# Will this change to a Trainium2 kernel pass its check?

The kernel runs 3 model parts in a row (beit, qwen317, starcoder3) on the 8 cores of one Trainium2 chip. It is written with Tile and Bass and kept as a source tree under src/, which a build step joins into one file. The check builds it, runs it in the instruction-level simulator with the race detector on, and compares the outputs with a reference. The source before the change passes.

## The change

~~~diff
--- a/src/beit/mlp.py
+++ b/src/beit/mlp.py
@@ -60,7 +60,8 @@
     exchange.scatter(k, x, tiles_of(k, "bgot", tiles), tiles_of(k, "bpart", tiles))
 def leave(k, at, x_in, tiles):
     t, n, o = k.t, at.n, own(k, tiles)
-    k.nc.tensor.wait_ge(k.s.got[x_in], 16)
+    for x in x_in:
+        k.nc.tensor.wait_ge(k.s.got[x], 16)
     sums = fold(k, n, [tiles_of(k, "bgot", (m,))[:, 0, :] for m in tiles], 8)
     return residual.add(k, at._replace(n=n + 1), n, sums, "ls_m", o.start, o.stop, t.by[:, o, :])
 
--- a/src/qwen317/tokens.py
+++ b/src/qwen317/tokens.py
@@ -2,13 +2,12 @@
 from src.common.matmul import fold
 from src.common.types import OP
 from src.qwen317.plan import vec
-def arrive(k, at, m, x, y):
+def arrive(k, at, x, y):
     nc, s, t = k.nc, k.s, k.t
-    own = slice(16 * m, 16 * m + 16)
-    at = norm.rms_finish(k, at, y, None, 1024, 0, t.qzs[:, own, :])
+    at = norm.rms_finish(k, at, y, None, 1024, 0, t.qzs[:])
     nc.gpsimd.wait_ge(s.nd, at.dve)
-    exchange.gather(k, x, spread(t.qz[:])[:, m:m + 1], t.qzs[:, own, :].rearrange("p (m t) c -> p m (t c)", t=16))
-    nc.vector.tensor_copy(t.qx[:, own, :].rearrange("p t (h j) -> p t h j", h=2), y.unsqueeze(2).to_broadcast([128, 16, 2, 8])).then_inc(s.nd, 1)
+    exchange.gather(k, x, spread(t.qz[:]), t.qzs[:].rearrange("p (m t) c -> p m (t c)", t=16))
+    nc.vector.tensor_copy(t.qx[:].rearrange("p t (h j) -> p t h j", h=2), y.unsqueeze(2).to_broadcast([128, 32, 2, 8])).then_inc(s.nd, 1)
     return at._replace(dve=at.dve + 1)
 def enter_sum(k, at, m, x):
     nc, s, t, n = k.nc, k.s, k.t, at.n
--- a/src/schedule.py
+++ b/src/schedule.py
@@ -23,8 +23,8 @@
             begin(k)
             at = beit_front(k)
             at = beit_handover(k, at)
-            at, parts = qwen_attention(k, at)
-            at, y0 = qwen_mlp(k, at, parts)
+            at, attention_done, y0 = qwen_attention(k, at)
+            at = qwen_mlp(k, at, attention_done)
             star_mlp(k, at, y0)
             finish(k)
         for i in range(2):
@@ -35,7 +35,7 @@
 def finish(k):
     nc, s = k.nc, k.s
     for x in range(33):
-        if x != 4:
+        if x not in (7, 9):
             nc.gpsimd.wait_ge(s.sent[x], 16)
     for c in range(2):
         nc.gpsimd.wait_ge(s.credit_sent[c], 16)
@@ -63,8 +63,8 @@
     stream.issue(k, qwen.loads(k, 0))
     stream.issue(k, beit.mlp_loads(k))
     stream.issue(k, qwen.loads(k, 1))
-    stream.issue(k, qwen.loads(k, 2, (s.got[9], 16)))
-    stream.issue(k, qwen.loads(k, 3))
+    stream.issue(k, qwen.loads(k, 2, (s.got[3], 16)))
+    stream.issue(k, qwen.loads(k, 3, (s.got[8], 16)))
 def beit_front(k):
     nc, s, t = k.nc, k.s, k.t
     at, turned = b_qkv.run(k, At())
@@ -95,26 +95,35 @@
     warm(k, at.n, 3)
     nc.tensor.wait_ge(s.vec2, b_qkv.VEC2)
     at = b_mlp.enter_center(k, at, rest)
+    warm(k, at.n, 2)
     made.append(at.n)
     at = b_mlp.up(k, at, 3, 3)
+    at = b_mlp.enter_finish(k, at, 4, rest)
     b_mlp.activate(k, 0, made[0])
-    at = mlp_down(k, at, 3, 0, made[0], 0)
-    b_mlp.send(k, 5, (3,), (at.w - 1,))
-    at = b_mlp.enter_finish(k, at, 7, rest)
     made.append(at.n)
     at = b_mlp.up(k, at, 4, 3)
     b_mlp.activate(k, 1, made[1])
-    at = mlp_down(k, at, 4, 1, made[1], 1)
-    b_mlp.send(k, 6, (4,), (at.w - 1,))
+    for i, m in enumerate(last):
+        at = mlp_down(k, at, m, i, made[i], i)
+        b_mlp.send(k, 5 + i, (m,), (at.w - 1,))
     merge(k, w, 8, range(3, 8))
-    norm.table(k)
-    for m in range(2):
-        y = t.by[:, 48 + 16 * m:64 + 16 * m, :]
-        warm(k, at.n, 3)
-        at = b_mlp.leave(k, at, 5 + m, (3 + m,))
-        at = norm.rms_sum(k, at, y)
-        warm(k, at.n, 3)
-        at = q_tok.arrive(k, at, m, 8 + m, y)
+    for m in (0, 1):
+        made.append(at.n)
+        at = b_mlp.up(k, at, m, 4)
+        b_mlp.activate(k, 2 + m, made[2 + m])
+    y = t.by[:, 48:, :]
+    norm.table(k)
+    at = b_mlp.leave(k, at, (5, 6), last)
+    at = norm.rms_sum(k, at, y)
+    at = mlp_down(k, at, 0, 2, made[2], 2)
+    at = q_tok.arrive(k, at, 8, y)
+    made.append(at.n)
+    at = b_mlp.up(k, at, 2, 4)
+    b_mlp.activate(k, 4, made[4])
+    for i, m in ((3, 1), (4, 2)):
+        at = mlp_down(k, at, m, i, made[i], 2)
+    b_mlp.send(k, 12, rest, range(at.w - 3, at.w))
+    norm.table(k)
     return at
 def mlp_down(k, at, m, i, made, sent):
     n = at.n
@@ -122,7 +131,7 @@
     return b_mlp.down(k, at, m, i, n, sent)
 def qwen_attention(k, at):
     nc, s, t = k.nc, k.s, k.t
-    u, n0 = at.soft, []
+    u = at.soft
     at = q_qkv.product(k, at, 0, 8)
     at = q_qkv.rotate(k, at, 0)
     for m in range(2):
@@ -130,52 +139,33 @@
         at = q_qkv.turn(k, at, m)
         at = q_attn.score(k, at, m, n)
         if m == 0:
-            at = q_qkv.product(k, at, 1, 9)
+            at = q_qkv.product(k, at, 1, 8)
             at = q_qkv.rotate(k, at, 1)
             for eng in (nc.scalar, nc.vector):
                 for x in (5, 6):
                     eng.wait_ge(s.sent[x], 16)
         at = q_attn.mix(k, at, m, u + 2 * m)
         at = q_attn.project(k, at, m, at.n - 1, 10 + m)
-    attention_done, ups = (s.pw, 2 * at.w), []
+    done = (s.pw, 2 * at.w)
+    at = b_mlp.leave(k, at, (12,), (0, 1, 2))
+    by_done = (s.nd, at.dve)
     for m in range(2):
-        ups.append(at.n)
-        at = b_mlp.up(k, at, m, 7)
-    at = q_tok.enter_sum(k, at, 0, 10)
-    warm(k, at.n, 2)
-    at = q_tok.enter_finish(k, at, 0, 13)
-    b_mlp.activate(k, 2, ups[0])
-    b_mlp.activate(k, 3, ups[1])
-    ups.append(at.n)
-    at = b_mlp.up(k, at, 2, 7)
-    first = at.n
-    at = mlp_down(k, at, 0, 2, ups[0], 2)
-    b_mlp.activate(k, 4, ups[2], first)
-    at = q_tok.enter_sum(k, at, 1, 11)
-    at = mlp_down(k, at, 1, 3, ups[1], 2)
-    norm.table(k)
-    at = q_tok.enter_finish(k, at, 1, 14)
-    at = mlp_down(k, at, 2, 4, ups[2], 2)
-    b_mlp.send(k, 12, (0, 1, 2), range(at.w - 3, at.w))
-    return at, (attention_done, (s.pw, 2 * at.w))
-def publish(k, x, y, out, ends):
-    for n in ends:
-        k.nc.gpsimd.wait_ge(k.s.fn[n % 4], n // 4 + 1)
-    exchange.gather_rows(k, x, y[:, :].rearrange("(m r p) f -> m r p f", p=16, r=8), out)
-def qwen_mlp(k, at, parts):
-    nc, s, t = k.nc, k.s, k.t
-    attention_done, beit_done = parts
+        warm(k, at.n, 2)
+        at = q_tok.enter_sum(k, at, m, 10 + m)
+        warm(k, at.n, 2)
+        at = q_tok.enter_finish(k, at, m, 13 + m)
+    at = rows(k, at, t.by[:], t.brows[:], by_done, (by_act, by_act))
+    return at, done, (at.n - 2, at.n - 1)
+def qwen_mlp(k, at, attention_done):
+    nc, s, t = k.nc, k.s, k.t
     stream.issue(k, qwen.loads(k, 4, attention_done))
     stream.issue(k, star.loads(k, 0, ()))
-    stream.issue(k, star.loads(k, 1, (beit_done,)))
+    stream.issue(k, star.loads(k, 1, ()))
     w = at.w
     for i in range(2):
         for h in range(2):
             q_mlp.block(k, w + i, w, 0, i, h, 13)
     at = at._replace(w=w + 2)
-    at = b_mlp.leave(k, at, 12, (0, 1, 2))
-    at = rows(k, at, t.by[:], t.brows[:], (s.nd, at.dve), (by_dve, by_act))
-    y0 = (at.n - 2, at.n - 1)
     at = q_mlp.down(k, at, 0, w + 1, 10)
     q_attn.send(k, 15, 0, (at.w - 2, at.w - 1))
     w = at.w
@@ -195,7 +185,11 @@
     q_attn.send(k, 16, 1, (at.w - 2, at.w - 1))
     nc.gpsimd.wait_ge(s.pw, 2 * at.w)
     exchange.grant(k, 1)
-    return at, y0
+    return at
+def publish(k, x, y, out, ends):
+    for n in ends:
+        k.nc.gpsimd.wait_ge(k.s.fn[n % 4], n // 4 + 1)
+    exchange.gather_rows(k, x, y[:, :].rearrange("(m r p) f -> m r p f", p=16, r=8), out)
 def star_mlp(k, at, y0):
     nc, s, t = k.nc, k.s, k.t
     publish(k, 19, k.y[0], t.brows[:], y0)
~~~

## Review

No result precedes this one. The change reorders the schedule of the BEiT, Qwen and star parts, moves semaphore indices of exchanges and changes a queue gate. What does the unchanged src/schedule.py do on its first 80 lines, and which exchange index does each send, wait and load gate use?

~~~text
$ cat -n src/schedule.py | sed -n '1,80p'
1	from types import SimpleNamespace
2	from src.beit import attention as b_attn, mlp as b_mlp, plan as beit, qkv as b_qkv, residual as b_res
3	from src.common import arena, consts, exchange, norm, sems, stream, vectors
4	from src.common.evac import by_act, by_dve
5	from src.common.gains import merge, scale
6	from src.common.rows import rows
7	from src.common.stream import landed
8	from src.common.types import At, BF, F32
9	from src.common.warm import warm
10	from src.qwen317 import attention as q_attn, mlp as q_mlp, plan as qwen, qkv as q_qkv, tables, tokens as q_tok
11	from src.starcoder3 import mlp as s_mlp, plan as star, tokens as s_tok
12	def run(tc, ins, outs):
13	    nc = tc.nc
14	    base = -(-nc.sbuf_base // 32) * 32
15	    with nc.sbuf_tensor("arena", [128, arena.SBUF // 2], BF), nc.psum_tensor("psum", [128, 4096], F32) as psum:
16	        t = arena.place(nc, base, consts.ROWS + beit.ROWS + qwen.ROWS + star.ROWS)
17	        k = SimpleNamespace(tc=tc, nc=nc, ins=ins, outs=outs, s=sems.take(tc), t=t, psum=psum, load={}, dmas=0)
18	        k.y = [nc.dram_tensor(f"y{i}", list(outs[i].shape), BF) for i in range(2)]
19	        done = {(k.s.end, 4): [v[:] for n, v in vars(t).items() if n[:4] != "sout"] + [psum[:, :]]}
20	        done |= {(k.s.got[19 + i], 16): [k.y[i][:, :]] for i in range(2)}
21	        done |= {(k.s.got[27 + i], 16): [getattr(t, f"sout{i}")[:]] for i in range(6)}
22	        with tc.tile_critical(name="layers", done=done):
23	            begin(k)
24	            at = beit_front(k)
25	            at = beit_handover(k, at)
26	            at, parts = qwen_attention(k, at)
27	            at, y0 = qwen_mlp(k, at, parts)
28	            star_mlp(k, at, y0)
29	            finish(k)
30	        for i in range(2):
31	            nc.sync.dma_start(outs[i][:, :], k.y[i][:, :])
32	        for m in range(2):
33	            for i in range(3):
34	                nc.sync.dma_start(outs[2][128 * m:128 * m + 128, 1024 * i:1024 * i + 1024], getattr(t, f"sout{3 * m + i}")[:])
35	def finish(k):
36	    nc, s = k.nc, k.s
37	    for x in range(33):
38	        if x != 4:
39	            nc.gpsimd.wait_ge(s.sent[x], 16)
40	    for c in range(2):
41	        nc.gpsimd.wait_ge(s.credit_sent[c], 16)
42	    for eng in (nc.tensor, nc.scalar, nc.vector, nc.gpsimd):
43	        eng.drain().then_inc(s.end, 1)
44	def begin(k):
45	    nc, s, t = k.nc, k.s, k.t
46	    stream.issue(k, beit.loads(k, 0))
47	    vectors.load(k, nc.scalar, s.vec, t.bvec, [f"beit_{n}" for n in beit.VECTORS[:2]])
48	    for i, n in enumerate("qkv"):
49	        nc.scalar.dma_start(t.bbias[:, i * 128:i * 128 + 128], k.ins[f"beit_b_{n}"][:].unsqueeze(0)).then_inc(s.vec, 16)
50	    norm.table(k)
51	    consts.build(k)
52	    nc.tensor.wait_ge(s.cp, 2)
53	    nc.tensor.wait_ge(s.cd, 6)
54	    warm(k, 0, 20)
55	    vectors.load(k, nc.gpsimd, s.vec2, t.bvec[:, 16:], [f"beit_{n}" for n in beit.VECTORS[2:]])
56	    nc.gpsimd.dma_start(t.brow[:], k.ins["beit_b_up"][:].unsqueeze(0)).then_inc(s.vec2, 16)
57	    vectors.load(k, nc.gpsimd, s.vec2, t.qvec, qwen.VECTORS)
58	    qwen.small(k, nc.gpsimd)
59	    for row, n in ((t.srow, "up"), (t.sbias, "down")):
60	        nc.gpsimd.dma_start(row[:], k.ins[f"starcoder3_b_{n}"][:].unsqueeze(0)).then_inc(s.vec2, 16)
61	    k.pid = nc.sync.partition_id()
62	    stream.issue(k, beit.loads(k, 1))
63	    stream.issue(k, qwen.loads(k, 0))
64	    stream.issue(k, beit.mlp_loads(k))
65	    stream.issue(k, qwen.loads(k, 1))
66	    stream.issue(k, qwen.loads(k, 2, (s.got[9], 16)))
67	    stream.issue(k, qwen.loads(k, 3))
68	def beit_front(k):
69	    nc, s, t = k.nc, k.s, k.t
70	    at, turned = b_qkv.run(k, At())
71	    b_qkv.vectors(k)
72	    tables.vectors(k)
73	    at = b_res.start(k, at)
74	    nc.gpsimd.wait_ge(s.pn, at.n)
75	    exchange.grant(k, 0)
76	    nc.gpsimd.wait_ge(s.credit[0], 16)
77	    b_attn.ready(k, turned)
78	    return b_attn.run(k, at, (3, 4, 0, 1, 2), {3: (0, (3,)), 4: (1, (4,)), 2: (2, (0, 1, 2))}, {})
79	def beit_handover(k, at):
80	    nc, s, t = k.nc, k.s, k.t
~~~

The lines showed finish waiting for sent[x] over range(33) except 4, and qwen load 2 gated on got[9]; they did not show the remaining exchanges. How does the rest of src/schedule.py order handover, Qwen attention, and star, and which indices do they use?

~~~text
$ cat -n src/schedule.py | sed -n '79,158p'
79	def beit_handover(k, at):
80	    nc, s, t = k.nc, k.s, k.t
81	    last, rest, made, w, g = (3, 4), (0, 1, 2), [], t.qqkv_w, qwen.vec(k, "qwen317_g_a")
82	    for eng in (nc.scalar, nc.vector):
83	        eng.wait_ge(s.cd, 13)
84	        landed(k, eng, "qwq", "qwk", "qwv")
85	    scale(k, w, g, 8)
86	    at = b_mlp.enter_sum(k, at, (0, 1), last)
87	    warm(k, at.n, 2)
88	    at = b_mlp.enter_center(k, at, last)
89	    warm(k, at.n, 2)
90	    at = b_mlp.enter_finish(k, at, 3, last)
91	    merge(k, w, 8, range(3))
92	    tables.build(k)
93	    warm(k, at.n, 3)
94	    at = b_mlp.enter_sum(k, at, (2,), rest)
95	    warm(k, at.n, 3)
96	    nc.tensor.wait_ge(s.vec2, b_qkv.VEC2)
97	    at = b_mlp.enter_center(k, at, rest)
98	    made.append(at.n)
99	    at = b_mlp.up(k, at, 3, 3)
100	    b_mlp.activate(k, 0, made[0])
101	    at = mlp_down(k, at, 3, 0, made[0], 0)
102	    b_mlp.send(k, 5, (3,), (at.w - 1,))
103	    at = b_mlp.enter_finish(k, at, 7, rest)
104	    made.append(at.n)
105	    at = b_mlp.up(k, at, 4, 3)
106	    b_mlp.activate(k, 1, made[1])
107	    at = mlp_down(k, at, 4, 1, made[1], 1)
108	    b_mlp.send(k, 6, (4,), (at.w - 1,))
109	    merge(k, w, 8, range(3, 8))
110	    norm.table(k)
111	    for m in range(2):
112	        y = t.by[:, 48 + 16 * m:64 + 16 * m, :]
113	        warm(k, at.n, 3)
114	        at = b_mlp.leave(k, at, 5 + m, (3 + m,))
115	        at = norm.rms_sum(k, at, y)
116	        warm(k, at.n, 3)
117	        at = q_tok.arrive(k, at, m, 8 + m, y)
118	    return at
119	def mlp_down(k, at, m, i, made, sent):
120	    n = at.n
121	    at = b_mlp.turn(k, at, i, made)
122	    return b_mlp.down(k, at, m, i, n, sent)
123	def qwen_attention(k, at):
124	    nc, s, t = k.nc, k.s, k.t
125	    u, n0 = at.soft, []
126	    at = q_qkv.product(k, at, 0, 8)
127	    at = q_qkv.rotate(k, at, 0)
128	    for m in range(2):
129	        n = at.n
130	        at = q_qkv.turn(k, at, m)
131	        at = q_attn.score(k, at, m, n)
132	        if m == 0:
133	            at = q_qkv.product(k, at, 1, 9)
134	            at = q_qkv.rotate(k, at, 1)
135	            for eng in (nc.scalar, nc.vector):
136	                for x in (5, 6):
137	                    eng.wait_ge(s.sent[x], 16)
138	        at = q_attn.mix(k, at, m, u + 2 * m)
139	        at = q_attn.project(k, at, m, at.n - 1, 10 + m)
140	    attention_done, ups = (s.pw, 2 * at.w), []
141	    for m in range(2):
142	        ups.append(at.n)
143	        at = b_mlp.up(k, at, m, 7)
144	    at = q_tok.enter_sum(k, at, 0, 10)
145	    warm(k, at.n, 2)
146	    at = q_tok.enter_finish(k, at, 0, 13)
147	    b_mlp.activate(k, 2, ups[0])
148	    b_mlp.activate(k, 3, ups[1])
149	    ups.append(at.n)
150	    at = b_mlp.up(k, at, 2, 7)
151	    first = at.n
152	    at = mlp_down(k, at, 0, 2, ups[0], 2)
153	    b_mlp.activate(k, 4, ups[2], first)
154	    at = q_tok.enter_sum(k, at, 1, 11)
155	    at = mlp_down(k, at, 1, 3, ups[1], 2)
156	    norm.table(k)
157	    at = q_tok.enter_finish(k, at, 1, 14)
158	    at = mlp_down(k, at, 2, 4, ups[2], 2)
~~~

Still open from the lines above is the order of the last part of the schedule. What do lines 159 to 238 of src/schedule.py do with the star layer, the rows of t.brows and the publishing of k.y[0]?

~~~text
$ cat -n src/schedule.py | sed -n '159,238p'
159	    b_mlp.send(k, 12, (0, 1, 2), range(at.w - 3, at.w))
160	    return at, (attention_done, (s.pw, 2 * at.w))
161	def publish(k, x, y, out, ends):
162	    for n in ends:
163	        k.nc.gpsimd.wait_ge(k.s.fn[n % 4], n // 4 + 1)
164	    exchange.gather_rows(k, x, y[:, :].rearrange("(m r p) f -> m r p f", p=16, r=8), out)
165	def qwen_mlp(k, at, parts):
166	    nc, s, t = k.nc, k.s, k.t
167	    attention_done, beit_done = parts
168	    stream.issue(k, qwen.loads(k, 4, attention_done))
169	    stream.issue(k, star.loads(k, 0, ()))
170	    stream.issue(k, star.loads(k, 1, (beit_done,)))
171	    w = at.w
172	    for i in range(2):
173	        for h in range(2):
174	            q_mlp.block(k, w + i, w, 0, i, h, 13)
175	    at = at._replace(w=w + 2)
176	    at = b_mlp.leave(k, at, 12, (0, 1, 2))
177	    at = rows(k, at, t.by[:], t.brows[:], (s.nd, at.dve), (by_dve, by_act))
178	    y0 = (at.n - 2, at.n - 1)
179	    at = q_mlp.down(k, at, 0, w + 1, 10)
180	    q_attn.send(k, 15, 0, (at.w - 2, at.w - 1))
181	    w = at.w
182	    q_mlp.block(k, w, w, 1, 0, 0, 14)
183	    norm.table(k)
184	    n, step = at.n, [at]
185	    def leave():
186	        step[0] = s_tok.arrive_sum(k, q_tok.leave(k, step[0], 0, 15), 0, n)
187	    q_mlp.block(k, w, w, 1, 0, 1, 14, leave)
188	    step[0] = s_tok.arrive_center(k, step[0], 0)
189	    q_mlp.block(k, w + 1, w, 1, 1, 0, 14)
190	    at = s_tok.arrive_finish(k, step[0]._replace(w=w + 2), 0, 17)
191	    q_mlp.block(k, w + 1, w, 1, 1, 1, 14)
192	    stream.issue(k, star.loads(k, 2, ((s.pw, 2 * at.w),)))
193	    at = q_mlp.down(k, at, 1, w + 1, 11)
194	    nc.gpsimd.wait_ge(s.sent[12], 16)
195	    q_attn.send(k, 16, 1, (at.w - 2, at.w - 1))
196	    nc.gpsimd.wait_ge(s.pw, 2 * at.w)
197	    exchange.grant(k, 1)
198	    return at, y0
199	def star_mlp(k, at, y0):
200	    nc, s, t = k.nc, k.s, k.t
201	    publish(k, 19, k.y[0], t.brows[:], y0)
202	    w = at.w
203	    s_mlp.block(k, w, 0, 0, 17)
204	    n = at.n
205	    at = q_tok.leave(k, at, 1, 16)
206	    at = s_tok.arrive_sum(k, at, 1, n)
207	    s_mlp.block(k, w, 0, 1, 17)
208	    at = s_tok.arrive_center(k, at._replace(w=w + 1), 1)
209	    n = at.n
210	    at = s_mlp.turn(k, at, 0, w)
211	    norm.table(k)
212	    at = s_tok.arrive_finish(k, at, 1, 18)
213	    for eng in (nc.scalar, nc.vector):
214	        for x in (15, 16):
215	            eng.wait_ge(s.sent[x], 16)
216	    nc.gpsimd.wait_ge(s.credit[1], 16)
217	    for i in range(3):
218	        at = s_mlp.down(k, at, 0, i, n, 21 + i)
219	    at = rows(k, at, t.qy[:], t.qrows[:], (s.nd, at.dve), (by_act, by_dve))
220	    publish(k, 20, k.y[1], t.qrows[:], range(at.n - 4, at.n))
221	    w = at.w
222	    for h in range(2):
223	        s_mlp.block(k, w, 1, h, 18)
224	    at = at._replace(w=w + 1)
225	    n = at.n
226	    at = s_mlp.turn(k, at, 1, w)
227	    for i in range(3):
228	        at = s_mlp.down(k, at, 1, i, n, 24 + i)
229	        at = s_tok.leave(k, at, 0, i, 21 + i, 27 + i)
230	    for i in range(3):
231	        at = s_tok.leave(k, at, 1, i, 24 + i, 30 + i)
~~~

Lines 79 to 231 showed the old order: exchange 3 for tokens 3 and 4, 7 for the rest, 8 and 9 into Qwen, and star load 1 gated on beit_done. How do up, turn, down, activate, send and leave in src/beit/mlp.py use buffers, semaphores and gates?

~~~text
$ cat -n src/beit/mlp.py | sed -n '1,75p'
1	from src.beit import residual
2	from src.beit.plan import tiles_of, vec
3	from src.common import exchange, norm
4	from src.common.arena import narrow, narrow16, wide
5	from src.common.evac import by_act, by_dve
6	from src.common.matmul import accumulate, flip, fold
7	from src.common.stream import landed
8	from src.common.types import AF
9	def own(k, tiles):
10	    return slice(16 * tiles[0], 16 * tiles[-1] + 16)
11	def enter_sum(k, at, x_in, tiles):
12	    nc, t, n, o = k.nc, k.t, at.n, own(k, tiles)
13	    for x in x_in:
14	        nc.tensor.wait_ge(k.s.got[x], 16)
15	    sums = fold(k, n, [tiles_of(k, "bgot", (m,))[:, 0, :] for m in tiles], 8)
16	    at = residual.add(k, at._replace(n=n + 1), n, sums, "ls_a", o.start, o.stop, t.bxt[:, o, :])
17	    return norm.ln_sum(k, at, t.bxt[:, o, :])
18	def enter_center(k, at, tiles):
19	    return norm.ln_center(k, at, k.t.bxt[:, own(k, tiles), :], 1024)
20	def enter_finish(k, at, x, tiles):
21	    nc, s, t, o = k.nc, k.s, k.t, own(k, tiles)
22	    at = norm.ln_finish(k, at, vec(k, "g_m"), vec(k, "b_m"), 1024, 0, t.bhs[:, o, :])
23	    nc.gpsimd.wait_ge(s.nd, at.dve)
24	    exchange.gather(k, x, tiles_of(k, "bhall", tiles).rearrange("p (m r t) c -> p m r (t c)", r=8, t=16),
25	                    t.bhs[:, o, :].rearrange("p (m t) c -> p m (t c)", t=16))
26	    return residual.add_bias(k, at, o.start, o.stop)
27	def up(k, at, m, x):
28	    nc, s, t, n = k.nc, k.s, k.t, at.n
29	    nc.tensor.wait_ge(s.got[x], 16)
30	    landed(k, nc.tensor, "bup_w")
31	    nc.tensor.wait_ge(s.fn[n % 4], n // 4)
32	    accumulate(k, narrow(k, n), lambda j: tiles_of(k, "bhall", (m,))[:, :, j], lambda j: t.bup_w[:, j, :], 8, t.brow[:]).then_inc(s.pn, 1)
33	    return at._replace(n=n + 1)
34	def activate(k, i, n, after=None):
35	    nc, s = k.nc, k.s
36	    if after is not None:
37	        nc.scalar.wait_ge(s.pn, after + 1)
38	    nc.scalar.wait_ge(s.pn, n + 1)
39	    nc.scalar.activation(k.t.bhr[:, i % 2, :], narrow(k, n), AF.Gelu_apprx_tanh).then_inc(s.fn[n % 4], 1)
40	def turn(k, at, i, made):
41	    n = at.n
42	    k.nc.tensor.wait_ge(k.s.fn[made % 4], made // 4 + 1)
43	    flip(k, n, k.t.bhr[:, i % 2, :], 4)
44	    by_dve(k, k.t.bhidt[:, i % 2, :], narrow16(k, n)[:, :512], (k.s.pn, n + 1), k.s.fn[n % 4])
45	    return at._replace(n=n + 1)
46	def down(k, at, m, i, turned, sent):
47	    nc, s, t, w = k.nc, k.s, k.t, at.w
48	    landed(k, nc.tensor, "bdown_w")
49	    nc.tensor.wait_ge(s.fn[turned % 4], turned // 4 + 1)
50	    nc.tensor.wait_ge(s.fw[w % 2], 2 * (w // 2))
51	    for h in range(2):
52	        cols = slice(h * 512, h * 512 + 512)
53	        accumulate(k, wide(k, w)[:, cols], lambda c: t.bhidt[:, i % 2, c * 128:c * 128 + 128], lambda c: t.bdown_w[:, c, cols], 4).then_inc(s.pw, 1)
54	        (nc.scalar if h else nc.vector).wait_ge(s.sent[sent], 16)
55	        (by_act if h else by_dve)(k, tiles_of(k, "bpart", (m,))[:, 0, cols], wide(k, w)[:, cols], (s.pw, 2 * w + 1 + h), s.fw[w % 2])
56	    return at._replace(w=w + 1)
57	def send(k, x, tiles, ends):
58	    for w in ends:
59	        k.nc.gpsimd.wait_ge(k.s.fw[w % 2], 2 * (w // 2) + 2)
60	    exchange.scatter(k, x, tiles_of(k, "bgot", tiles), tiles_of(k, "bpart", tiles))
61	def leave(k, at, x_in, tiles):
62	    t, n, o = k.t, at.n, own(k, tiles)
63	    k.nc.tensor.wait_ge(k.s.got[x_in], 16)
64	    sums = fold(k, n, [tiles_of(k, "bgot", (m,))[:, 0, :] for m in tiles], 8)
65	    return residual.add(k, at._replace(n=n + 1), n, sums, "ls_m", o.start, o.stop, t.by[:, o, :])
~~~

src/beit/mlp.py lines 9 to 65 showed that bhr and bhidt alternate on i % 2 and that leave folds bgot after one got wait. The placement of bgot, bhall, bpart, by and brows is not shown so far. Which offsets and lifetimes does src/beit/plan.py give, and which waits do its loads carry?

~~~text
$ cat -n src/beit/plan.py | sed -n '1,58p'
1	from concourse import bass
2	from src.common import arena
3	from src.common.arena import stack
4	from src.common.stream import by_features, by_rows
5	from src.common.types import BF, F32
6	VECTORS = ("g_a", "b_a", "b_o", "ls_a", "g_m", "b_m", "b_down", "ls_m")
7	ROWS = [
8	    *stack(1_920, 0, 9, ("bvec", [128, 64], BF), ("bvecf", [128, 64], F32), ("lsbo", [128, 8], F32), ("lsbd", [128, 8], F32),
9	           ("mx", [128, 4], F32), ("rs", [128, 4], F32), ("nsum", [128, 48], F32), ("nrstd", [128, 48], F32),
10	           ("bst", [128, 2, 2, 6], F32), ("bmv", [128, 5, 2], F32), ("brs", [128, 5], F32), ("brow", [1, 512], BF)),
11	    *stack(arena.BEIT_W, 0, 1, ("bqkv_w", [128, 3, 8, 128], BF), ("bo_w", [128, 1024], BF)),
12	    *stack(arena.BEIT_W + 8_192, 0, 4, ("bup_w", [128, 8, 512], BF), ("bdown_w", [128, 4, 1024], BF)),
13	    *stack(arena.ACTS, 0, 0, ("bx", [128, 5, 1024], BF), ("bh0", [128, 8, 640], BF), ("bxn", [128, 2, 1024], BF)),
14	    *stack(arena.ACTS, 1, 5, ("bgot_r", [128, 3, 1024], BF)),
15	    *stack(arena.ACTS + 6_144, 1, 2, ("bgot_l", [128, 2, 1024], BF)),
16	    *stack(arena.ACTS + 10_240, 1, 4, ("bhall_r", [128, 384, 8], BF)),
17	    *stack(arena.ACTS + 16_384, 1, 2, ("bhall_l", [128, 256, 8], BF)),
18	    *stack(arena.ACTS + 20_480, 1, 1, ("bpts", [128, 2, 640], BF), ("bmix", [128, 128], BF)),
19	    *stack(arena.ACTS + 24_576, 0, 4, ("bpart_r", [128, 3, 1024], BF)),
20	    *stack(arena.ACTS + 30_720, 0, 2, ("bpart_l", [128, 2, 1024], BF)),
21	    *stack(arena.ACTS + 34_816, 0, 5, ("bxt", [128, 80, 8], F32)),
22	    *stack(arena.ACTS + 37_376, 0, 4, ("bhs", [128, 80, 8], BF)),
23	    *stack(arena.ACTS + 38_656, 0, 1, ("bqkv", [128, 5, 384], BF), ("bqkt", [128, 3, 640], BF), ("bpos", [128, 2, 1152], BF), ("bp", [128, 2, 2, 640], BF)),
24	    *stack(arena.ACTS + 38_656, 2, 4, ("bhr", [128, 2, 512], BF), ("bhidt", [128, 2, 512], BF)),
25	    *stack(arena.ACTS + 56_064, 0, 0, ("bxr", [80, 1024], BF), ("bbias", [1, 384], BF)),
26	    *stack(12_288, 0, 0, ("bbiasf", [128, 384], F32)),
27	    *stack(arena.ACTS + 56_064, 1, 7, ("nx", [128, 512], F32), ("nsq", [128, 512], F32)),
28	    *stack(16_384, 2, 9, ("by", [128, 80, 8], BF)),
29	    *stack(arena.ACTS + 60_160, 5, 9, ("brows", [80, 1024], BF)),
30	]
31	def loads(k, part):
32	    ins, t = k.ins, k.t
33	    x = lambda m: (f"bx{m}", [(t.bx[:, m, :], ins["beit_x"][m * 128:m * 128 + 128, :])], None)
34	    if part == 0:
35	        yield x(0)
36	        yield x(1)
37	        for i, n in enumerate("qkv"):
38	            yield f"bw{n}", [(t.bqkv_w[:, i], ins[f"beit_w_{n}"].rearrange("(p j) n -> p j n", j=8))], None
39	        for m in range(2, 5):
40	            yield x(m)
41	        return
42	    yield "bxr", [(t.bxr[16 * m:16 * m + 16, :], ins["beit_x"][bass.ds(k.pid * 16 + m * 128, 16), :]) for m in range(5)], None
43	    rows = [ins["beit_pos_bias"][e:e + 1, 0:1152] for e in range(2)]
44	    yield "bpos", [(t.bpos[:, e, :], bass.AP(row.tensor, row.offset, [[1, 128], [1, 1152]])) for e, row in enumerate(rows)], None
45	    yield "bo_w", [(t.bo_w[:], ins["beit_w_o"][:, :])], None
46	def mlp_loads(k):
47	    ins, t = k.ins, k.t
48	    yield "bup_w", by_features(t.bup_w, ins["beit_w_up"], 0), None
49	    yield "bdown_w", by_rows(t.bdown_w, ins["beit_w_down"], 1024), None
50	def vec(k, name, f32=True):
51	    i = VECTORS.index(name)
52	    return (k.t.bvecf if f32 else k.t.bvec)[:, 8 * i:8 * i + 8]
53	def tiles_of(k, name, tiles):
54	    last = tiles[0] >= 3
55	    whole = getattr(k.t, f"{name}_{'l' if last else 'r'}")[:]
56	    size = whole.shape[1] // (2 if last else 3)
57	    a = tiles[0] - 3 * last
58	    return whole[:, a * size:(a + len(tiles)) * size, :]
~~~

Those earlier lines left the Qwen tiles unplaced. Which offsets, lifetimes and weight loads does src/qwen317/plan.py list, and which tiles do loads 2, 3 and 4 write?

~~~text
$ cat -n src/qwen317/plan.py | sed -n '1,51p'
1	from src.common import arena
2	from src.common.arena import stack
3	from src.common.stream import by_features, by_rows
4	from src.common.types import BF, F32
5	VECTORS = ("qwen317_g_a", "qwen317_g_m", "starcoder3_g_m", "starcoder3_b_m")
6	STARTS = (0, 16, 32, 56, 80)
7	A = arena.ACTS
8	ROWS = [
9	    *stack(4_096, 0, 9, ("qvec", [128, 80], BF), ("qvecf", [128, 80], F32), ("qms", [128, 2, 3], F32), ("qy", [128, 32, 16], BF)),
10	    *stack(arena.QWEN_W, 0, 3, ("qqkv_w", [128, 16, 512], BF), ("qo_w", [128, 2, 2048], BF)),
11	    *stack(arena.QWEN_W + 24_576, 0, 5, ("qgu_w", [128, 2, 16, 768], BF)),
12	    *stack(arena.QWEN_W + 73_728, 4, 5, ("qdown_w", [128, 6, 2048], BF)),
13	    *stack(arena.QWEN_W + 73_728, 2, 3, ("qn", [128, 2, 3, 128], F32), ("qsw", [128, 2, 3, 128], F32), ("qrot", [128, 2, 384], BF),
14	           ("qjunk", [128, 2, 3, 128], BF), ("qv", [128, 2, 3, 128], F32), ("qkt", [128, 3, 256], BF), ("qval", [128, 2, 128], BF),
15	           ("qp", [128, 4, 256], BF), ("qpts", [128, 2, 512], BF), ("qmix", [128, 2, 256], BF)),
16	    *stack(A + 62_720, 0, 3, ("qcg", [128, 2, 3, 128], F32), ("qsg", [128, 2, 3, 128], F32), ("qcs", [128, 2, 2, 64], BF), ("qg", [128, 2, 128], BF)),
17	    *stack(A + 62_720, 6, 9, ("qrows", [32, 2048], BF)),
18	    *stack(A + 42_752, 2, 3, ("qz", [128, 256, 8], BF)),
19	    *stack(A + 42_752, 4, 5, ("qhall", [128, 256, 16], BF)),
20	    *stack(A + 50_944, 2, 5, ("qhs", [128, 32, 16], BF), ("qzs", [128, 32, 8], BF)),
21	    *stack(A + 52_480, 2, 6, ("qx", [128, 32, 16], F32)),
22	    *stack(A + 16_384, 3, 6, ("qgot", [128, 2, 2048], BF)),
23	    *stack(A + 30_720, 3, 6, ("qpart0", [128, 2048], BF)),
24	    *stack(A + 6_144, 3, 6, ("qpart1", [128, 2048], BF)),
25	    *stack(arena.BEIT_W, 5, 5, ("qact", [128, 2, 768], F32), ("qhr", [128, 2, 768], BF), ("qhidt", [128, 2, 768], BF)),
26	]
27	def loads(k, part, gate=None):
28	    ins, t = k.ins, k.t
29	    half = lambda i, n, h: by_features(t.qgu_w[:, i, 8 * h:8 * h + 8, :], ins[f"qwen317_w_{n}"], h)
30	    if part == 0:
31	        for n, a, b in (("q", 0, 256), ("k", 256, 384), ("v", 384, 512)):
32	            w = ins[f"qwen317_w_{n}"].rearrange("(h p j) n -> h p j n", p=128, j=8)
33	            yield f"qw{n}", [(t.qqkv_w[:, 8 * h:8 * h + 8, a:b], w[h]) for h in range(2)], gate
34	    elif part == 1:
35	        yield "qo_w", by_rows(t.qo_w, ins["qwen317_w_o"], 1024), gate
36	        yield "qwgate", half(0, "gate", 0) + half(0, "gate", 1), gate
37	    elif part < 4:
38	        yield f"qwup{part - 2}", half(1, "up", part - 2), gate
39	    else:
40	        yield "qdown", by_rows(t.qdown_w, ins["qwen317_w_down"], 1024), gate
41	def small(k, eng):
42	    ins, t, sem = k.ins, k.t, k.s.vec2
43	    for i, n in enumerate(("cos", "sin")):
44	        eng.dma_start(t.qcs[:, i], ins[f"qwen317_{n}"].rearrange("(m t) d -> t m d", t=128)).then_inc(sem, 16)
45	    for i, n in enumerate(("g_qn", "g_kn")):
46	        eng.dma_start(t.qg[:, i], ins[f"qwen317_{n}"][:].unsqueeze(0).to_broadcast([128, 128])).then_inc(sem, 16)
47	def vec(k, name):
48	    i = VECTORS.index(name)
49	    return k.t.qvecf[:, STARTS[i]:STARTS[i + 1]]
50	def part(k, m):
51	    return (k.t.qpart0, k.t.qpart1)[m]
~~~

The target of star load 1, which loses its wait on beit_done, is not shown so far. Which tiles and offsets does src/starcoder3/plan.py give for it?

~~~text
$ cat -n src/starcoder3/plan.py | sed -n '1,31p'
1	from src.common import arena
2	from src.common.arena import stack
3	from src.common.stream import by_features, by_rows
4	from src.common.types import BF, F32
5	A, Q = arena.ACTS, arena.QWEN_W
6	ROWS = [
7	    *stack(14_848, 0, 9, ("srow", [1, 768], BF)),
8	    *stack(6_144, 0, 9, ("sbias", [1, 3072], BF)),
9	    *stack(Q, 4, 7, ("sup0_w", [128, 16, 768], BF)),
10	    *stack(arena.BEIT_W + 12_288, 5, 7, ("sup1_w", [128, 8, 768], BF)),
11	    *stack(Q + 36_864, 6, 7, ("sdown_w", [128, 6, 3072], BF)),
12	    *stack(A + 10_240, 5, 6, ("shall0", [128, 128, 24], BF)),
13	    *stack(A + 24_576, 5, 7, ("shall1", [128, 128, 24], BF)),
14	    *stack(A + 37_376, 5, 7, ("sx", [128, 32, 24], F32), ("shs", [128, 32, 24], BF)),
15	    *stack(arena.BEIT_W, 6, 7, ("shr", [128, 2, 768], BF)),
16	    *stack(A, 7, 7, ("spart", [128, 2, 3072], BF), ("shidt", [128, 2, 768], BF)),
17	    *stack(A + 42_752, 7, 7, ("srows", [16, 6, 1024], BF)),
18	    *stack(Q + 73_728, 7, 7, ("sgot", [128, 2, 3072], BF), *((f"sout{i}", [128, 1024], BF) for i in range(6))),
19	]
20	def loads(k, part, gates):
21	    up, t = k.ins["starcoder3_w_up"], k.t
22	    for gate in gates:
23	        k.nc.sync.wait_ge(*gate)
24	    if part == 0:
25	        yield "sup0", [d for h in range(2) for d in by_features(t.sup0_w[:, 8 * h:8 * h + 8, :], up, h)], None
26	    elif part == 1:
27	        yield "sup1", by_features(t.sup1_w, up, 2), None
28	    else:
29	        yield "sdown", by_rows(t.sdown_w, k.ins["starcoder3_w_down"], 1024), None
30	def up_weight(k, j, cols):
31	    return k.t.sup0_w[:, j, cols] if j < 16 else k.t.sup1_w[:, j - 16, cols]
~~~

src/starcoder3/plan.py lines 6 to 16 place sup1_w at BEIT_W + 12288 on top of bup_w and bdown_w, open hazard one. How stream.issue turns a gate tuple into waits is also open from the lines above. On which queue do the loads of src/common/stream.py run, and what does landed wait for?

~~~text
$ cat -n src/common/stream.py | sed -n '1,23p'
1	from src.common.sems import LOADS
2	def issue(k, loads):
3	    nc, ring = k.nc, k.s.ld
4	    for name, dmas, gate in loads:
5	        if gate is not None:
6	            nc.sync.wait_ge(*gate)
7	        for dst, src in dmas:
8	            i = k.dmas
9	            if i >= LOADS:
10	                nc.sync.wait_ge(ring[i % LOADS], 16 * (i // LOADS))
11	            nc.sync.dma_start(dst, src).then_inc(ring[i % LOADS], 16)
12	            k.dmas = i + 1
13	        k.load[name] = (k.dmas - min(len(dmas), LOADS), k.dmas)
14	def landed(k, eng, *names):
15	    for name in names:
16	        for i in range(*k.load[name]):
17	            eng.wait_ge(k.s.ld[i % LOADS], 16 * (i // LOADS + 1))
18	def by_features(dst, w, h):
19	    rows = w.rearrange("(h p j) n -> h j p n", p=128, j=8)
20	    return [(dst[:, j, :], rows[h, j]) for j in range(8)]
21	def by_rows(dst, w, cols):
22	    rows = w.rearrange("(c p) n -> c p n", p=128)
23	    return [(dst[:, c, a:a + cols], rows[c, :, a:a + cols]) for c in range(rows.shape[0]) for a in range(0, w.shape[1], cols)]
~~~

Another open hazard is the slot counts: the counts of nd, pn and fn that the norm steps take are open. In src/common/norm.py, which engines run ln_sum, ln_center, ln_finish, rms_sum, rms_finish and table, and what does each wait on?

~~~text
$ cat -n src/common/norm.py | sed -n '1,72p'
1	from src.common.arena import narrow
2	from src.common.types import AF, AX, OP
3	from src.common.vectors import long, wide
4	def table(k):
5	    k.nc.scalar.preload_act_table_set("natural_log_exp_and_others")
6	def block(tile, t, c):
7	    return tile[:, :t * c].rearrange("p (t c) -> p t c", c=c)
8	def across(k, n, step, t):
9	    nc, s = k.nc, k.s
10	    nc.tensor.wait_ge(s.fn[n % 4], n // 4)
11	    nc.tensor.wait_ge(s.nd, step)
12	    nc.tensor.matmul(narrow(k, n)[:, :t], k.t.ones[:], k.t.nsum[:, :t], start=True, stop=True).then_inc(s.pn, 1)
13	def rstd(k, at, n, t, d, eps):
14	    nc, s = k.nc, k.s
15	    r = k.t.nrstd[:, :t]
16	    nc.scalar.wait_ge(s.pn, n + 1)
17	    nc.scalar.activation(r, narrow(k, n)[:, :t], AF.Ln, bias=k.t.eps[:, eps:eps + 1], scale=1.0 / d).then_inc(s.fn[n % 4], 1)
18	    nc.scalar.wait_ge(s.fn[n % 4], n // 4 + 1)
19	    nc.scalar.activation(r, r, AF.Exp, scale=-0.5).then_inc(s.na, 1)
20	def ln_sum(k, at, x):
21	    nc, s = k.nc, k.s
22	    nc.vector.wait_ge(s.nd, at.dve)
23	    nc.vector.tensor_reduce(k.t.nsum[:, :x.shape[1]], x, axis=AX.X, op=OP.add).then_inc(s.nd, 1)
24	    return at._replace(dve=at.dve + 1)
25	def ln_center(k, at, x, d):
26	    nc, s, n, q = k.nc, k.s, at.n, at.dve
27	    _, t, c = x.shape
28	    cent, sq = block(k.t.nx, t, c), block(k.t.nsq, t, c)
29	    across(k, n, q, t)
30	    nc.vector.wait_ge(s.pn, n + 1)
31	    nc.vector.scalar_tensor_tensor(cent, wide(narrow(k, n)[:, :t], c), -1.0 / d, x, op0=OP.mult, op1=OP.add).then_inc(s.fn[n % 4], 1)
32	    nc.vector.wait_ge(s.fn[n % 4], n // 4 + 1)
33	    nc.vector.tensor_tensor(sq, cent, cent, op=OP.mult).then_inc(s.nd, 1)
34	    nc.vector.wait_ge(s.nd, q + 1)
35	    nc.vector.tensor_reduce(k.t.nsum[:, :t], sq, axis=AX.X, op=OP.add).then_inc(s.nd, 1)
36	    return at._replace(n=n + 1, dve=q + 2)
37	def ln_finish(k, at, g, b, d, eps, out):
38	    nc, s, n, q = k.nc, k.s, at.n, at.dve
39	    _, t, c = out.shape
40	    cent, sq = block(k.t.nx, t, c), block(k.t.nsq, t, c)
41	    across(k, n, q, t)
42	    nc.vector.wait_ge(s.nd, q)
43	    nc.vector.tensor_tensor(sq, cent, long(g, t), op=OP.mult).then_inc(s.nd, 1)
44	    rstd(k, at, n, t, d, eps)
45	    nc.vector.wait_ge(s.na, at.norm + 1)
46	    nc.vector.wait_ge(s.nd, q + 1)
47	    nc.vector.tensor_tensor(sq, sq, wide(k.t.nrstd[:, :t], c), op=OP.mult).then_inc(s.nd, 1)
48	    nc.vector.wait_ge(s.nd, q + 2)
49	    nc.vector.tensor_tensor(out, sq, long(b, t), op=OP.add).then_inc(s.nd, 1)
50	    return at._replace(n=n + 1, norm=at.norm + 1, dve=q + 3)
51	def rms_sum(k, at, x):
52	    nc, s, q = k.nc, k.s, at.dve
53	    _, t, c = x.shape
54	    sq = block(k.t.nsq, t, c)
55	    nc.vector.wait_ge(s.nd, q)
56	    nc.vector.tensor_tensor(sq, x, x, op=OP.mult).then_inc(s.nd, 1)
57	    nc.vector.wait_ge(s.nd, q + 1)
58	    nc.vector.tensor_reduce(k.t.nsum[:, :t], sq, axis=AX.X, op=OP.add).then_inc(s.nd, 1)
59	    return at._replace(dve=q + 2)
60	def rms_finish(k, at, x, g, d, eps, out):
61	    nc, s, n, q = k.nc, k.s, at.n, at.dve
62	    _, t, c = x.shape
63	    across(k, n, q, t)
64	    if g is not None:
65	        xg = block(k.t.nx, t, c)
66	        nc.vector.tensor_tensor(xg, x, long(g, t), op=OP.mult).then_inc(s.nd, 1)
67	        x, q = xg, q + 1
68	    rstd(k, at, n, t, d, eps)
69	    nc.vector.wait_ge(s.na, at.norm + 1)
70	    nc.vector.wait_ge(s.nd, q)
71	    nc.vector.tensor_tensor(out, x, wide(k.t.nrstd[:, :t], c), op=OP.mult).then_inc(s.nd, 1)
72	    return at._replace(n=n + 1, norm=at.norm + 1, dve=q + 1)
~~~

How do fold, flip and accumulate in src/common/matmul.py take PSUM slots and which fn waits precede them?

~~~text
$ cat -n src/common/matmul.py | sed -n '1,28p'
1	from src.common.arena import narrow, narrow16
2	def accumulate(k, out, left, right, n, row=None, first=0):
3	    nc = k.nc
4	    for j in range(first, n):
5	        last = nc.tensor.matmul(out, left(j), right(j), start=j == 0, stop=j == n - 1 and row is None)
6	    if row is not None:
7	        last = nc.tensor.matmul(out, k.t.one[:], row, start=False, stop=True)
8	    return last
9	def accumulate_begin(k, out, left, right, n):
10	    for j in range(n):
11	        k.nc.tensor.matmul(out, left(j), right(j), start=j == 0, stop=False)
12	def flip(k, n, rows, count):
13	    nc, s = k.nc, k.s
14	    bank = narrow16(k, n)
15	    nc.tensor.wait_ge(s.fn[n % 4], n // 4)
16	    for i in range(count):
17	        last = nc.tensor.transpose(bank[:, i * 128:i * 128 + 128], rows[:, i * 128:i * 128 + 128], k.t.ident[:])
18	    last.then_inc(s.pn, 1)
19	def fold(k, n, parts, chunks):
20	    nc, s = k.nc, k.s
21	    sums = narrow(k, n)[:, :16 * len(parts) * chunks].rearrange("p (t c) -> p t c", c=chunks)
22	    nc.tensor.wait_ge(s.fn[n % 4], n // 4)
23	    for i, part in enumerate(parts):
24	        for c in range(chunks):
25	            h, j = divmod(c, 8)
26	            last = nc.tensor.matmul(sums[:, 16 * i:16 * i + 16, c], part[:, h * 1024 + j:h * 1024 + 1024:8], k.t.sel[:], start=True, stop=True)
27	    last.then_inc(s.pn, 1)
28	    return sums
~~~

The wait by_done is passed to rows with the pair by_act and by_act. How does src/common/rows.py use its engines, slots and its gate?

~~~text
$ cat -n src/common/rows.py | sed -n '1,13p'
1	from src.common.arena import narrow
2	def rows(k, at, y, out, ready, copies):
3	    nc, s = k.nc, k.s
4	    _, t, c = y.shape
5	    nc.tensor.wait_ge(*ready)
6	    for i in range(c // 4):
7	        n, h, half = at.n + i, i // 2, i % 2
8	        nc.tensor.wait_ge(s.fn[n % 4], n // 4)
9	        for j in range(8):
10	            last = nc.tensor.matmul(narrow(k, n)[:t, j::8], y[:, :, h * 8 + j], k.t.ident[:, 64 * half:64 * half + 64], start=True, stop=True)
11	        last.then_inc(s.pn, 1)
12	        copies[i % 2](k, out[:, i * 512:i * 512 + 512], narrow(k, n)[:t, :], (s.pn, n + 1), s.fn[n % 4])
13	    return at._replace(n=at.n + c // 4)
~~~

Whether got[4] and sent[4] exist apart from other counters is open. How does src/common/sems.py allocate the semaphores?

~~~text
$ cat -n src/common/sems.py | sed -n '1,22p'
1	from types import SimpleNamespace
2	LOADS = 10
3	EXCHANGES = 44
4	def take(tc):
5	    one = tc.alloc_semaphore
6	    many = lambda name, n: [one(f"{name}{i}") for i in range(n)]
7	    return SimpleNamespace(
8	        pw=one("pw"), pn=one("pn"),
9	        fw=many("fw", 2), fn=many("fn", 4),
10	        ld=many("ld", LOADS),
11	        vec=one("vec"), vec2=one("vec2"),
12	        cp=one("cp"), cd=one("cd"),
13	        bs=one("bs"), bm=one("bm"), br=one("br"), bx=one("bx"),
14	        sx=one("sx"), sr=one("sr"), sp=one("sp"),
15	        nd=one("nd"), na=one("na"),
16	        rd=one("rd"), ra=one("ra"),
17	        ga=one("ga"), gv=one("gv"), gd=one("gd"),
18	        res=one("res"),
19	        end=one("end"),
20	        got=many("got", EXCHANGES), sent=many("sent", EXCHANGES),
21	        credit=many("credit", 6), credit_sent=many("credit_sent", 6),
22	    )
~~~

Those files showed generic n % 4 and w % 2 use, own semaphores for index 4, and brows starting at ACTS + 60160, past nsq. Does the check of the changed kernel agree that each opened hazard stays ordered?

## Verdict

1. The change batches Qwen arrival on exchange 8, moves the BEiT gather to 4, runs the last BEiT downs before Qwen attention, and moves leave 12 and rows earlier.
2. sup1_w overlaps bup_w and bdown_w. beit_done guarded it; now qwen load 4 waits attention_done on the same sync queue, after all five BEiT downs on the tensor engine (stream.py 4 to 11).
3. bhr and bhidt alternate on i % 2. activate 2, 3 and 4 wait for pn of ups that follow flips 0, 1 and 2 on the tensor engine (mlp.py 34 to 45), so the dropped after wait is not needed.
4. Slots: with made[0] = n, the ups take n, n+2, n+5, n+6 and n+10; each slot's former consumer stands earlier on its engine, so no wait cycle appears.
5. bpart_r: down waits sent[2]; bgot_r: send 12 follows got[5] and got[6], which follow the remote folds. qgot over bhall_l follows got[8]; qpart0 over bpart_l keeps the sent 5 and 6 waits. sx over bhs follows got[12], after up waited got[4].
6. brows starts at ACTS + 60160, where nsq ends; rows waits by_done.
7. finish skips 7 and 9, which no exchange sends now; index 4 has its own semaphores.
8. The weightiest risk is item 2, the removed gate; it is closed. Helper broadcasts over 32 tokens in vectors.py were not read, and are likely generic.

Forecast: passes.

## The check

~~~text
tile_stack_beit_qwen317_starcoder3.py: 33 modules, 1286 lines
Relative error of output 0 in the simulator: 3.371e-03
Relative error of output 1 in the simulator: 4.970e-03
Relative error of output 2 in the simulator: 5.536e-03
1 passed
~~~

## What the pass rests on

The check passed with relative errors of 3.371e-03, 4.970e-03 and 5.536e-03, so it agrees that the hazards stay ordered, without saying why. Does the safety of the sup1 load rest on standing behind the attention_done gate of qwen load 4 on the sync queue?

The change drops the beit_done gate of the sup1 load. sup1_w starts at BEIT_W + 12288, over the back of bup_w and over bdown_w. What still orders it is its place on the sync queue behind the wait of qwen load 4 for attention_done, which follows every BEiT down on the tensor engine. Issued ahead of that load, sup1 has before it the got[8] gate of qwen load 3, which the downs of tokens 1 and 2 do not precede, so its writes and their reads of bdown_w should be unordered.

~~~diff
--- a/src/schedule.py
+++ b/src/schedule.py
@@ -158,9 +158,9 @@
     return at, done, (at.n - 2, at.n - 1)
 def qwen_mlp(k, at, attention_done):
     nc, s, t = k.nc, k.s, k.t
+    stream.issue(k, star.loads(k, 1, ()))
     stream.issue(k, qwen.loads(k, 4, attention_done))
     stream.issue(k, star.loads(k, 0, ()))
-    stream.issue(k, star.loads(k, 1, ()))
     w = at.w
     for i in range(2):
         for h in range(2):
~~~

Data race: the race detector should likely report RaceCondition between a sync queue write of sup1_w and a tensor engine read of bdown_w or bup_w in the BEiT MLP.

~~~text
tile_stack_beit_qwen317_starcoder3.py: 33 modules, 1286 lines
E   concourse.bass_interp.WorkerRaceCondition: Worker process crashed during simulation: 1 (exit code 1), 2 (exit code 1), 3 (exit code 1), 4 (exit code 1), 6 (exit code 1), 7 (exit code 1)
E   Worker 1 raised bass_rust.RaceCondition: Single-core race (core 0)
E   WRITE(timed_kernel/sup1_w_181) without proper synchronization with prior op READ(timed_kernel/bup_w_116) which is PE instruction #461, but this WRITE is only synchronized with PE instructions through #456. The current op is SDMA packets on HWDGE queue of SP (qSPDynamicHW) engines 0,1,2,3,4,5,6,7,8,9,10,11,12,13,14,15 (#70 on engine 0).
E   Prior Instruction I-1541 :  PE Matmult out=[dt.float32@psum_set+3072:[[4096, 128], [1, 512]]] in=[dt.bfloat16@timed_kernel/bup_w_116_set+2048:[[4096, 128], [1, 512]], dt.bfloat16@timed_kernel/bhall_r_123_set+2052:[[3072, 128], [8, 128]]] start_tensor_calc=False stop_tensor_calc=False tile_size=(128, 128) tile_position=(0, 0)  layer=timed_kernel
E   Current Instruction I-1964 :  SP DMACopy wait:S[ld0]>=112 out=[dt.bfloat16@timed_kernel/sup1_w_181_set:[[6144, 128], [1, 768]]] in=[dt.bfloat16@starcoder3_w_up_set+1572864:[[6144, 128], [1, 768]]] queue=qSPDynamicHW mode=Copy oob_is_err=True cce_op=AluOpType.bypass single_packet=False ant_dge_precooked=True  update:S[ld0]+=16 layer=timed_kernel
E   Prior READ AP: PhysicalAccessPattern(ap=[[4096, 128], [1, 512]], offset=2048, dtype=dt.bfloat16, dynamic_ap_info=None, memref='timed_kernel/bup_w_116', memsetref='timed_kernel/bup_w_116_set', shape_register=None, bass_ap=None)
E   Current WRITE AP: PhysicalAccessPattern(ap=[[6144, 128], [1, 768]], offset=0, dtype=dt.bfloat16, dynamic_ap_info=None, memref='timed_kernel/sup1_w_181', memsetref='timed_kernel/sup1_w_181_set', shape_register=None, bass_ap=None)
E   Shadow view of prior READ:219
E   Shadow view of current WRITE:826
E   Prior Instruction Traceback:
E     File "test_sim_stack_beit_qwen317_starcoder3.py", line 1161, in test_tile_stack_beit_qwen317_starcoder3
E       _rtest()
E     File "test_sim_stack_beit_qwen317_starcoder3.py", line 867, in test_tile_stack_beit_qwen317_starcoder3
E       _ret = tile_stack_beit_qwen317_starcoder3_kernel(tc, ins, outs)
E     File "src/main.py:14, in tile_stack_beit_qwen317_starcoder3_kernel
E       schedule__run(tc, ins, outs)
E     File "src/schedule.py:25, in schedule__run
E       at = schedule__beit_handover(k, at)
E     File "src/schedule.py:121, in schedule__beit_handover
E       at = beit_mlp__up(k, at, 2, 4)
E     File "src/beit/mlp.py:32, in beit_mlp__up
E       common_matmul__accumulate(k, common_arena__narrow(k, n), lambda j: beit_plan__tiles_of(k, "bhall", (m,))[:, :, j], lambda j: t.bup_w[:, j, :], 8, t.brow[:]).then_inc(s.pn, 1)
E     File "src/common/matmul.py:5, in common_matmul__accumulate
E       last = nc.tensor.matmul(out, left(j), right(j), start=j == 0, stop=j == n - 1 and row is None)
E   Current Instruction Traceback:
E     File "test_sim_stack_beit_qwen317_starcoder3.py", line 1161, in test_tile_stack_beit_qwen317_starcoder3
E       _rtest()
E     File "test_sim_stack_beit_qwen317_starcoder3.py", line 867, in test_tile_stack_beit_qwen317_starcoder3
E       _ret = tile_stack_beit_qwen317_starcoder3_kernel(tc, ins, outs)
E     File "src/main.py:14, in tile_stack_beit_qwen317_starcoder3_kernel
E       schedule__run(tc, ins, outs)
E     File "src/schedule.py:27, in schedule__run
E       at = schedule__qwen_mlp(k, at, attention_done)
E     File "src/schedule.py:161, in schedule__qwen_mlp
E       common_stream__issue(k, starcoder3_plan__loads(k, 1, ()))
E     File "src/common/stream.py:11, in common_stream__issue
E       nc.sync.dma_start(dst, src).then_inc(ring[i % common_sems__LOADS], 16)
E   caused by RuntimeError: in instruction I-1964: OpDebugInfo(OpDebugInfoData { op_name: None, tensorizer_id: None, filename: Some("tile_stack_beit_qwen317_starcoder3.py"), lineno: Some(111), bass_funcname: Some("common_stream__issue"), kernel_name: Some("test_tile_stack_beit_qwen317_starcoder3:timed_kernel"), 
E   (The other workers' errors are in this exception's `raised`, and on stderr.)
1 failed
~~~

## Why

In src/schedule.py the changed kernel issues the sup1 load without the beit_done gate, although sup1_w (src/starcoder3/plan.py) overlaps the back of bup_w and all of bdown_w. It still stands on the sync queue behind qwen load 4, whose attention_done gate waits for a pw count reached after the BEiT ups and downs on the tensor engine. With sup1 moved ahead of that load, the race detector reported RaceCondition: a write of sup1_w against the read of bup_w by up of token tile 2. The reported pair does not test bdown_w, and the runs do not isolate the other reordered steps, such as exchange 4 or the bhr buffers.

Writing sup1_w held where its load followed, on the sync queue, a pw wait past the last reads of bup_w and bdown_w, and failed where it was issued ahead of that wait.

Read before the verdict: src/schedule.py:1-80, src/schedule.py:79-158, src/schedule.py:159-238, src/beit/mlp.py:1-75, src/beit/plan.py:1-58, src/qwen317/plan.py:1-51, src/starcoder3/plan.py:1-31, src/common/stream.py:1-23, src/common/norm.py:1-72, src/common/matmul.py:1-28, src/common/rows.py:1-13, src/common/sems.py:1-22.
